# Will this change to a Trainium2 kernel pass its check?

The kernel runs 3 model parts in a row (whispd, granmoe, helium) on the 8 cores of one Trainium2 chip. It is written with Tile and Bass and kept as a source tree under src/, which a build step joins into one file. The check builds it, runs it in the instruction-level simulator with the race detector on, and compares the outputs with a reference. The source before the change passes.

## The change

~~~diff
--- a/src/schedule.py
+++ b/src/schedule.py
@@ -9,7 +9,7 @@
 from src.helium import qkv as helium_qkv
 from src.helium import tokens as helium_tokens
 from src.whispd import biases, cross_attn, cross_kv, cross_q, handover, loads, mlp, norms, out_proj, qkv, self_attn
-NORM = 28
+NORM = 20
 def emit(k):
     every = loads.weights(k) + granmoe_loads.weights(k) + helium_loads.weights(k)
     pace.set(every)
@@ -54,7 +54,6 @@
     consts.around_values(k)
     biases.keys_kept(k)
     cross_kv.keys_copied(k, 0)
-    consts.below_keys(k, 0, 4)
     cross_kv.product_values(k, 0, index)
     cross_kv.values_copied(k, 0)
     qkv.queries(k, index)
@@ -64,7 +63,7 @@
     self_attn.maxima(k)
     cross_kv.turned(k, 1, index)
     cross_kv.lifted(k, 1)
-    consts.below_keys(k, 4, 10)
+    consts.below_keys(k, 0, 4)
     warm.spin(k, 6, bank=0)
     self_attn.rows(k)
     biases.values(k)
@@ -88,8 +87,9 @@
             cross_kv.keys_copied(k, i)
         cross_kv.product_values(k, i, index)
         cross_kv.values_copied(k, i)
+        if i < 5:
+            consts.below_keys(k, 2 * i + 2, 2 * i + 4)
         if i == 2:
-            consts.below_keys(k, 10, 12)
             out_proj.seed_x(k, index)
         if i != 2:
             cross_kv.piece(k, max(i - 2, 0))
@@ -106,14 +106,14 @@
     cross_attn.emit(k, lambda: out_proj.seed_bias(k))
     cross_attn.finish(k)
     out_proj.gather(k, "heads2", t.mix_t2, t.mix_all2, ("cross.mix_t", 1))
-    warm.spin(k, 34, bank=3)
-    mlp.seed(k)
+    warm.spin(k, 44, bank=3)
     granmoe_tokens.gain(k)
     consts.emit_folds(k)
     cache.rotation(k)
     out_proj.project(k, "heads2", index, "wco", t.mix_all2)
 def feed_forward(k, index):
     warm.spin(k, NORM, bank=3)
+    mlp.seed(k)
     norms.before_mlp(k)
     tables.gelu(k)
     mlp.up(k, index)
~~~

## Review

The change moves the consts.below_keys calls, moves mlp.seed from before the gather's follow-up into feed_forward, and alters warm.spin counts and NORM. It touches the loop over cross_kv blocks and the tail with mlp.seed. This read is to show src/schedule.py from line 80 on, with the loop bounds and what follows the moved lines.

~~~text
$ cat -n src/schedule.py | sed -n '80,159p'
80	    out_proj.project(k, "heads", index, "wo", t.mix_all)
81	def source_tiles(k, index):
82	    for i in range(1, 6):
83	        if i < 5:
84	            cross_kv.turned(k, i + 1, index)
85	            cross_kv.lifted(k, i + 1)
86	        if i > 1:
87	            cross_kv.product_keys(k, i, index)
88	            cross_kv.keys_copied(k, i)
89	        cross_kv.product_values(k, i, index)
90	        cross_kv.values_copied(k, i)
91	        if i == 2:
92	            consts.below_keys(k, 10, 12)
93	            out_proj.seed_x(k, index)
94	        if i != 2:
95	            cross_kv.piece(k, max(i - 2, 0))
96	        if i == 3:
97	            cross_q.seed(k)
98	            norms.other_gains(k)
99	def cross_attention(k, index):
100	    t = k.t
101	    wait(k, k.pe, ("kv.keys", 12))
102	    warm.spin(k, 24, bank=6)
103	    norms.before_cross(k)
104	    cross_q.emit(k, index)
105	    warm.spin(k, 8, bank=6)
106	    cross_attn.emit(k, lambda: out_proj.seed_bias(k))
107	    cross_attn.finish(k)
108	    out_proj.gather(k, "heads2", t.mix_t2, t.mix_all2, ("cross.mix_t", 1))
109	    warm.spin(k, 34, bank=3)
110	    mlp.seed(k)
111	    granmoe_tokens.gain(k)
112	    consts.emit_folds(k)
113	    cache.rotation(k)
114	    out_proj.project(k, "heads2", index, "wco", t.mix_all2)
115	def feed_forward(k, index):
116	    warm.spin(k, NORM, bank=3)
117	    norms.before_mlp(k)
118	    tables.gelu(k)
119	    mlp.up(k, index)
120	    mlp.quarter(k)
121	    tables.logs(k)
122	    mlp.down(k, index)
123	    handover.scatter(k)
124	    fold.expert(k, 0, index)
125	    handover.emit(k)
126	    fold.expert(k, 1, index)
127	def granmoe(k, index):
128	    cache.zeros(k)
129	    exchange.blank_elsewhere(k, k.t.y0, k.t.y0_rest, k.t.y1, k.t.y2)
130	    granmoe_tokens.spread(k)
131	    granmoe_tokens.factor(k)
132	    tables.silu(k)
133	    handover.rows(k)
134	    experts.emit(k, index)
135	    combine.part(k)
136	def helium(k, index):
137	    tables.logs(k)
138	    combine.scatter_helium(k)
139	    cache.keys(k, 0, index)
140	    cache.keys(k, 1, index)
141	    combine.gather_helium(k)
142	    cache.keys(k, 2, index)
143	    warm.spin(k, 8, bank=4)
144	    helium_tokens.emit(k)
145	    combine.scattered(k)
146	    settle_whispd(k)
147	    helium_qkv.project(k, index)
148	    helium_qkv.rotate(k)
149	    attend.scores(k)
150	    attend.soft(k)
151	    attend.turned(k)
152	    attend.mix(k, index)
153	    combine.output(k)
154	    output.residual(k)
155	    warm.spin(k, 12, bank=7)
156	    output.emit(k, index)
157	def settle_whispd(k):
158	    within = exchange.WITHIN
159	    exchange.left(k, k.pool, ("heads", within), *((f"kv.in{n}", count) for n, count in enumerate(cross_kv.ARRIVED)), ("heads2", within), ("slices", within))
~~~

The diff calls below_keys and mlp.seed at new places and changes the counts of two warm.spin calls where they stand. This search is to show where each of them is defined and called across src.

~~~text
$ grep -rnE 'below_keys|def seed|\.seed\(|def spin|warm\.spin|NORM' src
src/schedule.py:12:NORM = 28
src/schedule.py:28:    warm.spin(k, 26, bank=3, on=k.t.turn_all)
src/schedule.py:52:    qkv.seed(k)
src/schedule.py:57:    consts.below_keys(k, 0, 4)
src/schedule.py:67:    consts.below_keys(k, 4, 10)
src/schedule.py:68:    warm.spin(k, 6, bank=0)
src/schedule.py:72:    warm.spin(k, 5, bank=0)
src/schedule.py:75:    warm.spin(k, 8, bank=3)
src/schedule.py:92:            consts.below_keys(k, 10, 12)
src/schedule.py:97:            cross_q.seed(k)
src/schedule.py:102:    warm.spin(k, 24, bank=6)
src/schedule.py:105:    warm.spin(k, 8, bank=6)
src/schedule.py:109:    warm.spin(k, 34, bank=3)
src/schedule.py:110:    mlp.seed(k)
src/schedule.py:116:    warm.spin(k, NORM, bank=3)
src/schedule.py:143:    warm.spin(k, 8, bank=4)
src/schedule.py:155:    warm.spin(k, 12, bank=7)
src/common/warm.py:1:def spin(k, count, bank=7, on=None):
src/common/consts.py:28:def below_keys(k, lo, hi):
src/common/prenorm.py:40:            warm.spin(k, 3, bank=1)
src/whispd/cross_attn.py:68:            warm.spin(k, 4, bank=6)
src/whispd/cross_attn.py:91:    warm.spin(k, 3, bank=4)
src/whispd/cross_attn.py:93:    warm.spin(k, 6, bank=4)
src/whispd/cross_q.py:8:def seed(k):
src/whispd/cross_q.py:18:                warm.spin(k, 2, bank=6)
src/whispd/handover.py:24:    warm.spin(k, 28, bank=4)
src/whispd/handover.py:37:    warm.spin(k, 50, bank=4)
src/whispd/mlp.py:10:def seed(k):
src/whispd/out_proj.py:8:def seed_x(k, index):
src/whispd/out_proj.py:14:def seed_bias(k):
src/whispd/qkv.py:10:def seed(k):
~~~

The diff, with the loop bounds of the schedule, showed that the new ranges are 0 to 4, then 4-6, 6-8, 8-10 and 10-12 for i from 1 to 4, and the search placed below_keys in src/common/consts.py line 28. This read asks what below_keys writes, on which engine and with which signals.

~~~text
$ cat -n src/common/consts.py | sed -n '1,75p'
1	from src.common.kinds import ADD, FREE, GE, NE
2	from src.common.order import wait
3	HIDDEN = -float(2**100)
4	def emit(k):
5	    t, dve, pool, d = k.t, k.dve, k.pool, k.sem("consts.dve")
6	    dve.memset(t.turn_all[:], 1.0).then_inc(k.sem("consts.warm"), 1)
7	    dve.memset(t.ident[:], 0.0)
8	    dve.memset(t.seat[0:96], 0.0)
9	    dve.memset(t.seat[96:97], 1.0)
10	    dve.memset(t.mask[:, 0:192], 0.0)
11	    dve.memset(t.mask[:, 192:288], HIDDEN)
12	    dve.memset(t.mask_t[:, 0:2, :], 0.0)
13	    dve.memset(t.mask_t[:, 2, :], HIDDEN).then_inc(d, 1)
14	    dve.memset(t.ones_col[:], 1.0)
15	    dve.memset(t.quarter[:], 0.25)
16	    for tensor, value in ((t.keys, 1.0), (t.queries, 0.0), (t.queries_c, 0.0)):
17	        dve.memset(tensor[64:128], value)
18	    dve.memset(t.ones[:], 1.0).then_inc(d, 1)
19	    wait(k, pool, ("consts.dve", 1))
20	    selects = ((t.ident[:], NE, 1, 128), (t.mask[:, 96:192], GE, 1, 96), (t.mask_t[:, 1, :], GE, -1, 96), (t.seat[0:96], NE, 1, 96))
21	    for step, (out, op, sign, n) in enumerate(selects):
22	        wait(k, pool, ("consts.pool", step))
23	        fill = 1.0 if op == NE else HIDDEN
24	        pool.affine_select(out=out, in_=out, compare_op=op, fill=fill, base=0, pattern=[[-sign, n]], channel_multiplier=sign).then_inc(k.sem("consts.pool"), 1)
25	def around_values(k):
26	    k.dve.memset(k.t.values[:, :, :, 64], 1.0)
27	    k.dve.memset(k.t.values_c[:, 0:6, 64:208], 1.0).then_inc(k.sem("consts.dve"), 1)
28	def below_keys(k, lo, hi):
29	    k.dve.memset(k.t.keys_c[64:128, lo:hi], 1.0).then_inc(k.sem("consts.below"), hi - lo)
30	def emit_folds(k):
31	    t, dve, d = k.t, k.dve, k.sem("consts.dve")
32	    with k.nc.allow_low_precision(reason="sums of one 1 and zeros"):
33	        for out, rows, n in ((t.fold24, 96, 24), (t.fold16, 128, 16), (t.fold3, 24, 3)):
34	            copies = t.ident[0:rows, 0:rows].rearrange("r (c i) -> r i c", i=n)
35	            dve.tensor_reduce(out=out[:], in_=copies, axis=FREE, op=ADD).then_inc(d, 1)
36	        dve.tensor_tensor(out=t.batch[:], in0=t.ident[0:64, 0:24], in1=t.ident[0:64, 32:56], op=ADD).then_inc(d, 1)
37	    wait(k, dve, ("consts.dve", 7))
38	    dve.memset(t.strip[:], 0.0).then_inc(d, 1)
39	    wait(k, dve, ("consts.dve", 8))
40	    dve.tensor_copy(out=t.strip[:, 168:192], in_=t.ident[0:24, 0:24]).then_inc(d, 1)
~~~

The search placed mlp.seed at src/whispd/mlp.py line 10. This read asks which engine seeds which bank, what it waits for, and which later lines use the seeded banks.

~~~text
$ cat -n src/whispd/mlp.py | sed -n '1,75p'
1	from src.common import exchange
2	from src.common.kinds import ADD, FN
3	from src.common.matmul import chain, row
4	from src.common.order import wait
5	from src.common.prenorm import ORDER, ready
6	from src.common.stream import need
7	from src.whispd.config import B_DOWN, B_UP, ROWS
8	from src.whispd.cross_kv import ARRIVED
9	from src.whispd.out_proj import HALVES
10	def seed(k):
11	    t = k.t
12	    for m in range(6):
13	        row(k.pe, _hidden(k, m), t.rows[0:1, B_UP + 128 * m : B_UP + 128 * m + 128], t.ones[0:1, 0:96], opens=m % 3 == 0)
14	    for bank, lo, hi in HALVES:
15	        row(k.pe, k.ps[6 + bank][0:ROWS, 0 : hi - lo], t.quarter[0:1, 0:96], t.rows[0:1, B_DOWN + lo : B_DOWN + hi], opens=True)
16	def _hidden(k, m):
17	    return k.ps[4 + m // 3][:, m % 3 * 96 : m % 3 * 96 + 96]
18	def up(k, index):
19	    t = k.t
20	    for i in range(6):
21	        need(k, k.pe, index, f"wup.{i}")
22	    for m in range(6):
23	        for c in ORDER:
24	            if m == 0:
25	                ready(k, k.pe, "ln_m", c)
26	            last = chain(k.pe, _hidden(k, m), [(t.wup[:, c, 128 * m : 128 * m + 128], t.h_t[:, c, 0:96])])
27	        if m % 3 == 2:
28	            last.then_inc(k.sem("mlp.up"), 1)
29	    exchange.left(k, k.act, *((f"kv.in{n}", count) for n, count in enumerate(ARRIVED)))
30	    for i in range(2):
31	        wait(k, k.act, ("mlp.up", i + 1))
32	        k.act.activation(out=t.hid_t[:, 3 * i : 3 * i + 3, :], in_=k.ps[4 + i][:, 0:288].rearrange("f (m q) -> f m q", m=3), func=FN.Gelu_apprx_tanh).then_inc(k.sem("mlp.act"), 1)
33	def quarter(k):
34	    wait(k, k.act, ("ln_m.dve", 5), ("ln_m.act", 3))
35	    for bank, lo, hi in HALVES:
36	        k.act.mul(k.t.quarter_x[:, lo:hi], k.ps[bank][0:ROWS, 0 : hi - lo], 0.25).then_inc(k.sem("mlp.quarter"), 1)
37	def down(k, index):
38	    t = k.t
39	    for i in range(6):
40	        need(k, k.pe, index, f"wdown.{i}")
41	    for bank, lo, hi in HALVES:
42	        for m in range(6):
43	            wait(k, k.pe, ("mlp.act", m // 3 + 1))
44	            last = chain(k.pe, k.ps[6 + bank][0:ROWS, 0 : hi - lo], [(t.hid_t[:, m, :], t.wdown[:, m, lo:hi])])
45	        last.then_inc(k.sem("mlp.down"), 1)
46	    for bank, lo, hi in HALVES:
47	        wait(k, k.dve, ("mlp.down", bank + 1), ("mlp.quarter", bank + 1))
48	        k.dve.tensor_tensor(out=t.part[:, lo:hi], in0=k.ps[6 + bank][0:ROWS, 0 : hi - lo], in1=t.quarter_x[:, lo:hi], op=ADD).then_inc(k.sem("mlp.part"), 1)
~~~

The schedule showed cross_kv calls around the moved below_keys but not their bodies. This read asks what cross_kv copies, lifts and waits on, and which signals its engines raise.

~~~text
$ cat -n src/whispd/cross_kv.py | sed -n '1,80p'
1	from src.common import exchange
2	from src.common.matmul import chain
3	from src.common.order import wait
4	from src.common.stream import need
5	from src.common.transpose import turn
6	from src.whispd import biases
7	from src.whispd.config import E, HEADS, WIDE
8	from src.whispd.qkv import pair_and_third
9	OWN = 6
10	PIECES = ((0, 2, 0), (2, 4, 1), (4, 5, 1), (5, 6, 1))
11	ARRIVED = [2 * exchange.ACROSS * sum(n == m for _, _, m in PIECES) for n in (0, 1)]
12	KEYS = (6, 0, 6, 5, 6, 5)
13	VALUES = (0, 2, 3, 2, 3, 2)
14	def values(t, i):
15	    return t.values_c[:, i, 0 : HEADS * WIDE].rearrange("p (h e) -> p h e", h=HEADS)
16	def turned(k, i, index):
17	    t = k.t
18	    need(k, k.pe, index, f"mem.{(0, 1, 1, 3, 3, 3)[i]}")
19	    wait(k, k.pe, ("kv.mem_t", i))
20	    turn(k.pe, [(k.pb[7][:, c * 128 : c * 128 + 128], t.mem[:, i, c:768:6]) for c in range(6)], t.ident).then_inc(k.sem("kv.turned"), 1)
21	def lifted(k, i):
22	    t = k.t
23	    wait(k, k.act, ("kv.turned", i + 1), ("kv.pv", max(i - 1, 0)))
24	    k.act.copy(out=t.mem_t[:, i % 2], in_=k.pb[7][:, 0:768].rearrange("p (c r) -> p c r", c=6)).then_inc(k.sem("kv.mem_t"), 1)
25	def product_keys(k, i, index):
26	    t, ps, mem_t = k.t, k.ps[KEYS[i]], k.t.mem_t[:, i % 2]
27	    if i == 0:
28	        need(k, k.pe, index, "wck.0")
29	    wait(k, k.pe, ("kv.keys", max(2 * i - 2, 0)), ("kv.mem_t", i + 1))
30	    for n, (out, cols) in enumerate(pair_and_third(ps, 128)):
31	        last = chain(k.pe, out, [(t.wck[:, c, cols], mem_t[:, c, :]) for c in range(6)], opens=n == 0)
32	    last.then_inc(k.sem("kv.pk"), 1)
33	def product_values(k, i, index):
34	    t, mem_t = k.t, k.t.mem_t[:, i % 2]
35	    if i == 0:
36	        need(k, k.pe, index, "wcv.0")
37	    wait(k, k.pe, ("kv.vals", max(i - 1, 0)), ("kv.mem_t", i + 1))
38	    chain(k.pe, k.ps[VALUES[i]][:, 0:192], [(mem_t[:, c, :], t.wcv[:, c, :]) for c in range(6)], opens=True).then_inc(k.sem("kv.pv"), 1)
39	def keys_copied(k, i):
40	    wait(k, k.dve, ("kv.pk", i + 1), ("bias.dve", 2))
41	    biases.keys_out(k, k.t.keys_c[0:E, i], k.ps[KEYS[i]], 0, 128, k.sem("kv.keys"))
42	def values_copied(k, i):
43	    wait(k, k.act, ("kv.pv", i + 1), *((("consts.dve", 3),) if i == 0 else ()))
44	    by_head = k.ps[VALUES[i]][:, 0:192].rearrange("r (h e) -> r h e", h=HEADS)
45	    k.act.copy(out=values(k.t, i)[:, :, 0:E], in_=by_head).then_inc(k.sem("kv.vals"), 1)
46	def piece(k, n):
47	    t, (lo, hi, count) = k.t, PIECES[n]
48	    wait(k, k.pool, ("kv.keys", 2 * hi), ("kv.vals", hi))
49	    flat = lambda ap: ap.rearrange("p i h e -> p (i h e)")
50	    exchange.across_halves(k, f"kv.in{count}", [
51	        (flat(t.keys_c[0:E, OWN + lo : OWN + hi]), flat(t.keys_c[0:E, lo:hi])),
52	        tuple(t.values_c[:, a + lo : a + hi].rearrange("p i w -> p (i w)") for a in (OWN, 0)),
53	    ])
~~~

The lines read show below_keys writes keys_c[64:128] on DVE and raises consts.below by hi-lo; mlp.seed writes banks 4 to 7 on PE without a wait. This search asks who waits for consts.below and where keys_c is used or placed.

~~~text
$ grep -rnE 'consts\.below|keys_c' src
src/schedule.py:56:    cross_kv.keys_copied(k, 0)
src/schedule.py:57:    consts.below_keys(k, 0, 4)
src/schedule.py:67:    consts.below_keys(k, 4, 10)
src/schedule.py:77:    cross_kv.keys_copied(k, 1)
src/schedule.py:88:            cross_kv.keys_copied(k, i)
src/schedule.py:92:            consts.below_keys(k, 10, 12)
src/common/consts.py:29:    k.dve.memset(k.t.keys_c[64:128, lo:hi], 1.0).then_inc(k.sem("consts.below"), hi - lo)
src/whispd/cross_attn.py:17:        wait(k, k.pe, *(((("cq.act", 2), ("kv.keys", 8), ("consts.below", 12)), (("kv.keys", 12),), ())[j]))
src/whispd/cross_attn.py:22:    chain(k.pe, bank[0:ROWS, :].rearrange("q (i r) -> q i r", i=4), [(t.queries_c[:, h, :], t.keys_c[:, 4 * j : 4 * j + 4, h, :])], opens=True).then_inc(k.sem("cross.s"), 1)
src/whispd/cross_attn.py:47:        last = k.pe.matmul(bank[:, i * 96 : i * 96 + 96], lhsT=t.keys_c[:, 4 * j + i, h, :], rhs=t.queries_c[:, h, :], start=i == 0, stop=True, skip_group_check=True)
src/whispd/cross_kv.py:39:def keys_copied(k, i):
src/whispd/cross_kv.py:41:    biases.keys_out(k, k.t.keys_c[0:E, i], k.ps[KEYS[i]], 0, 128, k.sem("kv.keys"))
src/whispd/cross_kv.py:51:        (flat(t.keys_c[0:E, OWN + lo : OWN + hi]), flat(t.keys_c[0:E, lo:hi])),
src/whispd/plan.py:43:    ("keys_c", [128, 12, 3, 128], BF16),
src/whispd/plan.py:54:OVER_KEYS, _ = lay("state", AT["keys_c"], [
src/whispd/plan.py:58:OWN, OVER_END = lay("state", AT["keys_c"] + 7680, [("own", [24, 768], BF16)])
src/granmoe/plan.py:18:assert LOW_END <= before.AT["keys_c"]
src/granmoe/plan.py:19:HIGH, HIGH_END = lay("state", before.AT["keys_c"], [
src/granmoe/plan.py:24:assert HIGH_END <= before.AT["keys_c"] + 7680
src/helium/plan.py:51:assert LOW_END <= whispd.AT["keys_c"]
~~~

The search earlier showed three spins in src/whispd/cross_attn.py but not the banks its work occupies. This read asks which banks 4 to 7 it uses, who reads them last, and what waits stand on PE.

~~~text
$ cat -n src/whispd/cross_attn.py | sed -n '1,80p'
1	from concourse import mybir
2	from src.common import exchange, softmax, warm
3	from src.common.kinds import FREE
4	from src.common.matmul import chain
5	from src.common.order import wait
6	from src.common.transpose import turn
7	from src.whispd.config import E, HEADS, ROWS, SCALE, TILES, WIDE
8	from src.whispd.cross_kv import ARRIVED, values
9	ROUNDS = 3
10	ORDER = tuple((h, j) for h in range(HEADS) for j in range(ROUNDS))
11	RING = 2
12	SHIFTED = (5, 7)
13	def scores(k, n):
14	    t, (h, j) = k.t, ORDER[n]
15	    bank = k.ps[2 + n % RING]
16	    if n < ORDER.index((0, j)) + 1:
17	        wait(k, k.pe, *(((("cq.act", 2), ("kv.keys", 8), ("consts.below", 12)), (("kv.keys", 12),), ())[j]))
18	        if j:
19	            exchange.landed(k, k.pe, f"kv.in{j - 1}", ARRIVED[j - 1])
20	    if n >= RING:
21	        wait(k, k.pe, ("cross.max", n - RING + 1))
22	    chain(k.pe, bank[0:ROWS, :].rearrange("q (i r) -> q i r", i=4), [(t.queries_c[:, h, :], t.keys_c[:, 4 * j : 4 * j + 4, h, :])], opens=True).then_inc(k.sem("cross.s"), 1)
23	    k.dve.wait_ge(k.sem("cross.s"), n + 1)
24	    at = ROUNDS * h + j
25	    softmax.negated_max(k.dve, t.neg9[:, at : at + 1], bank[0:ROWS, :]).then_inc(k.sem("cross.max"), 1)
26	    if j == ROUNDS - 1:
27	        k.dve.wait_ge(k.sem("cross.max"), n + 1)
28	        k.dve.tensor_reduce(out=t.neg[:, h : h + 1], in_=t.neg9[:, 3 * h : 3 * h + 3], axis=FREE, op=mybir.AluOpType.min).then_inc(k.sem("cross.min"), 1)
29	def max_row(k, h):
30	    t = k.t
31	    wait(k, k.pe, ("cross.min", h + 1), ("cross.row", h))
32	    src = k.ps[4][E : E + 1, h * 96 : h * 96 + 96]
33	    softmax.max_row(k.pe, src, t.neg[:, h : h + 1], t.ident).then_inc(k.sem("cross.r"), 1)
34	def row_copy(k, h):
35	    engine = k.dve if h == HEADS - 1 else k.act
36	    copy = engine.tensor_copy if h == HEADS - 1 else engine.copy
37	    engine.wait_ge(k.sem("cross.r"), h + 1)
38	    if h == HEADS - 1:
39	        engine.wait_ge(k.sem("cross.row"), h)
40	    copy(out=k.t.queries_c[E : E + 1, h, :], in_=k.ps[4][E : E + 1, h * 96 : h * 96 + 96]).then_inc(k.sem("cross.row"), 1)
41	def shifted(k, h, j):
42	    t, u = k.t, ROUNDS * h + j
43	    bank = k.ps[SHIFTED[u % 2]]
44	    wait(k, k.pe, ("cross.exp", u - 1) if u >= 2 else ("kv.vals", 6))
45	    wait(k, k.pe, ("cross.row", h + 1))
46	    for i in range(4):
47	        last = k.pe.matmul(bank[:, i * 96 : i * 96 + 96], lhsT=t.keys_c[:, 4 * j + i, h, :], rhs=t.queries_c[:, h, :], start=i == 0, stop=True, skip_group_check=True)
48	    last.then_inc(k.sem("cross.st"), 1)
49	    k.act.wait_ge(k.sem("cross.st"), u + 1)
50	    out = t.probs_c[:, h, 4 * j : 4 * j + 4, :]
51	    softmax.weights(k.act, out, bank[:, 0:384].rearrange("r (i q) -> r i q", i=4), SCALE).then_inc(k.sem("cross.exp"), 1)
52	def _mixed(k, h):
53	    return k.ps[3 if h == HEADS - 1 else 6][0:ROWS, h * WIDE : h * WIDE + WIDE]
54	def mix(k, h):
55	    t = k.t
56	    for i in range(TILES):
57	        if i % 4 == 0:
58	            wait(k, k.pe, ("cross.exp", ROUNDS * h + i // 4 + 1))
59	        last = chain(k.pe, _mixed(k, h), [(t.probs_c[:, h, i, :], values(t, i)[:, h, :])], opens=h in (0, HEADS - 1) and i == 0)
60	    if h > 0:
61	        last.then_inc(k.sem("cross.pv"), 1)
62	def emit(k, beside):
63	    for n in range(4):
64	        scores(k, n)
65	        if n == 1:
66	            beside()
67	        if n > 1:
68	            warm.spin(k, 4, bank=6)
69	    max_row(k, 0)
70	    row_copy(k, 0)
71	    scores(k, 4)
72	    shifted(k, 0, 0)
73	    scores(k, 5)
74	    shifted(k, 0, 1)
75	    shifted(k, 0, 2)
76	    scores(k, 6)
77	    max_row(k, 1)
78	    row_copy(k, 1)
79	    scores(k, 7)
80	    shifted(k, 1, 0)
~~~

The earlier lines showed that mlp.py takes HALVES from out_proj but not its banks. This read asks which banks out_proj seeds and projects into, and what its gather waits for or overwrites.

~~~text
$ cat -n src/whispd/out_proj.py | sed -n '1,60p'
1	from src.common import exchange
2	from src.common.kinds import ds
3	from src.common.matmul import chain, row
4	from src.common.order import wait
5	from src.common.stream import need
6	from src.whispd.config import B_CO, ROWS
7	HALVES = ((0, 0, 512), (1, 512, 768))
8	def seed_x(k, index):
9	    need(k, k.pe, index, "x")
10	    wait(k, k.pe, ("vec.out", 32), ("consts.pool", 4), ("bias.dve", 3), ("kv.keys", 4))
11	    x = k.t.x[:].rearrange("q p d -> q (p d)")
12	    for bank, lo, hi in HALVES:
13	        chain(k.pe, k.ps[bank][0:ROWS, 0 : hi - lo], [(k.t.seat[:], x[:, ds(k.at.pe_half + lo, hi - lo)])], opens=True)
14	def seed_bias(k):
15	    wait(k, k.pe, ("vec.mlp", 80), ("ln_c.dve", 5), ("ln_c.act", 3))
16	    for bank, lo, hi in HALVES:
17	        row(k.pe, k.ps[bank][0:ROWS, 0 : hi - lo], k.t.ones[0:1, 0:96], k.t.rows[0:1, B_CO + lo : B_CO + hi])
18	def gather(k, name, src, out, after):
19	    wait(k, k.pool, after)
20	    exchange.within_half(k, name, lambda g, member: (out[32 * g : 32 * g + 32].rearrange("p j q -> p (j q)"), src[:]))
21	def project(k, name, index, weights, mixed):
22	    w = getattr(k.t, weights)
23	    for i in range(6):
24	        need(k, k.pe, index, f"{weights}.{i}")
25	    exchange.landed(k, k.pe, name, exchange.WITHIN)
26	    for bank, lo, hi in HALVES:
27	        chain(k.pe, k.ps[bank][0:ROWS, 0 : hi - lo], [(mixed[:, j, :], w[:, j, lo:hi]) for j in range(6)]).then_inc(k.sem(name + ".pe"), 1)
28	def residual(k, name):
29	    return [(k.ps[bank][0:ROWS, 0 : hi - lo], lo, [(name + ".pe", bank + 1)]) for bank, lo, hi in HALVES]
~~~

The schedule showed norms.before_cross and norms.before_mlp but not their arguments. This read asks which banks and tiles each passes to the shared norm code.

~~~text
$ cat -n src/whispd/norms.py | sed -n '1,75p'
1	from src.common import prenorm
2	from src.common.order import wait
3	from src.common.stream import need
4	from src.whispd import config as c
5	from src.whispd.out_proj import residual
6	def _of(k, first):
7	    return k.t.gains[:, first : first + 6]
8	def _tiles(k):
9	    return [[(k.t.x[0:96, i, lo : lo + 384], lo, []) for lo in (0, 384)] for i in range(2)]
10	def statistics(k, index):
11	    need(k, k.dve, index, "x")
12	    prenorm.statistics(k, "ln_a", _tiles(k))
13	def normalize(k):
14	    prenorm.normalize(k, "ln_a", _tiles(k))
15	def first_gains(k):
16	    t = k.t
17	    k.dve.wait_ge(k.sem("vec.gain"), 32)
18	    k.dve.tensor_copy(out=t.gains[:, 0:12], in_=t.gains_in[:, 0:12]).then_inc(k.sem("gains.dve"), 1)
19	def turn_in(k):
20	    t = k.t
21	    k.dve.wait_ge(k.sem("gains.dve"), 1)
22	    k.act.wait_ge(k.sem("gains.dve"), 1)
23	    ready = [[("ln_a.dve", 8 + 2 * i), ("consts.pool", 1)] for i in range(2)]
24	    prenorm.transposed(k, "ln_a", 2, _of(k, c.GAIN_A), _of(k, c.BIAS_A), 2, t.h_t, ready)
25	def other_gains(k):
26	    wait(k, k.dve, ("vec.cross", 48), ("vec.mlp", 80))
27	    k.dve.tensor_copy(out=k.t.gains[:, 12:36], in_=k.t.gains_in[:, 12:36]).then_inc(k.sem("gains.dve"), 1)
28	    k.dve.wait_ge(k.sem("gains.dve"), 2)
29	    k.act.wait_ge(k.sem("gains.dve"), 2)
30	def before_cross(k):
31	    wait(k, k.pe, ("kv.vals", 6))
32	    prenorm.residual(k, "ln_c", residual(k, "heads"), _of(k, c.GAIN_C), _of(k, c.BIAS_C), 2, k.t.h_t[:, :, 0:96])
33	def before_mlp(k):
34	    prenorm.residual(k, "ln_m", residual(k, "heads2"), _of(k, c.GAIN_M), _of(k, c.BIAS_M), 2, k.t.h_t[:, :, 0:96])
~~~

The search showed keys_c laid in src/whispd/plan.py line 43, with overlays at lines 54 and 58, and mlp.seed reads t.rows. This read asks which tensors share bytes with rows and keys_c.

~~~text
$ cat -n src/whispd/plan.py | sed -n '1,75p'
1	from src.common import plan as shared
2	from src.common.arena import lay
3	from src.common.kinds import BF16, F32
4	STREAM, _ = lay("stream", 0, [
5	    ("wq", [128, 6, 192], BF16),
6	    ("wk", [128, 6, 192], BF16),
7	    ("wv", [128, 6, 192], BF16),
8	    ("mem", [128, 6, 768], BF16),
9	    ("wck", [128, 6, 192], BF16),
10	    ("wcv", [128, 6, 192], BF16),
11	    ("wo", [128, 6, 768], BF16),
12	    ("wcq", [128, 6, 192], BF16),
13	    ("wco", [128, 6, 768], BF16),
14	    ("wup", [128, 6, 768], BF16),
15	    ("wdown", [128, 6, 768], BF16),
16	])
17	CONSTS, CONSTS_END = lay("consts", shared.END, [
18	    ("rows", [1, 3456], BF16),
19	    ("gains_in", [128, 36], BF16),
20	    ("gains", [128, 36], F32),
21	    ("k_bias", [128, 2, 3], F32),
22	    ("v_bias", [128, 2, 192], BF16),
23	])
24	STATE, STATE_END = lay("state", 0, [
25	    ("x", [97, 2, 768], BF16),
26	    ("xn", [96, 2, 768], BF16),
27	    ("h_t", [128, 6, 192], BF16),
28	    ("ln_stats", [96, 2, 2, 6], F32),
29	    ("ln_mean", [96, 2, 2], F32),
30	    ("ln_rstd", [96, 2], F32),
31	    ("ln_shift", [96, 1], F32),
32	    ("neg", [96, 3], BF16),
33	    ("neg9", [96, 9], F32),
34	    ("inverse", [96, 3], F32),
35	    ("queries", [128, 3, 96], BF16),
36	    ("keys", [128, 3, 192], BF16),
37	    ("values", [96, 2, 3, 65], BF16),
38	    ("probs", [96, 2, 288], BF16),
39	    ("mixed", [96, 192], BF16),
40	    ("mix_t", [32, 576], BF16),
41	    ("mix_all", [128, 6, 96], BF16),
42	    ("queries_c", [128, 3, 96], BF16),
43	    ("keys_c", [128, 12, 3, 128], BF16),
44	    ("values_c", [128, 12, 208], BF16),
45	    ("mem_t", [128, 2, 6, 128], BF16),
46	    ("mix_t2", [32, 576], BF16),
47	    ("mix_all2", [128, 6, 96], BF16),
48	    ("slices", [96, 768], BF16),
49	    ("y0", [128, 768], BF16),
50	])
51	AT = {name: at for name, _, _, _, at in STATE}
52	OVER_X, _ = lay("state", AT["x"], [("probs_c", [128, 3, 12, 96], BF16)])
53	OVER_PROBS, _ = lay("state", AT["x"], [("quarter_x", [96, 768], F32)])
54	OVER_KEYS, _ = lay("state", AT["keys_c"], [
55	    ("hid_t", [128, 6, 96], BF16),
56	    ("part", [96, 768], BF16),
57	])
58	OWN, OVER_END = lay("state", AT["keys_c"] + 7680, [("own", [24, 768], BF16)])
59	AT |= {name: at for name, _, _, _, at in OVER_KEYS}
60	assert OVER_END <= AT["values_c"]
61	OVER_MEM, _ = lay("state", AT["mem_t"] + 1536, [("y0_rest", [64, 768], BF16)])
62	PLACES = STREAM + CONSTS + STATE + OWN + OVER_MEM + OVER_X + OVER_PROBS + OVER_KEYS
~~~

In the new loop of the diff, keys_copied, which waits on DVE, stands before below_keys for i from 2 to 4. cross_attn.py line 53 puts the last head's mix in bank 3, and line 80 was the last read, so the finish is still open. This read asks how emit and finish end and which waits PE meets there.

~~~text
$ cat -n src/whispd/cross_attn.py | sed -n '78,125p'
78	    row_copy(k, 1)
79	    scores(k, 7)
80	    shifted(k, 1, 0)
81	    scores(k, 8)
82	    mix(k, 0)
83	    shifted(k, 1, 1)
84	    shifted(k, 1, 2)
85	    max_row(k, 2)
86	    row_copy(k, 2)
87	    shifted(k, 2, 0)
88	    mix(k, 1)
89	    shifted(k, 2, 1)
90	    shifted(k, 2, 2)
91	    warm.spin(k, 3, bank=4)
92	    mix(k, 2)
93	    warm.spin(k, 6, bank=4)
94	def finish(k):
95	    t, d = k.t, k.sem("cross.div")
96	    by_head = lambda ap: ap.rearrange("q (h e) -> q h e", h=HEADS)
97	    two, one = slice(0, HEADS - 1), slice(HEADS - 1, HEADS)
98	    bias, at = t.v_bias[0:ROWS, 0, :], 0
99	    for n, (some, bank) in enumerate(((two, 6), (one, 3))):
100	        wait(k, k.dve, ("cross.pv", n + 1))
101	        mixed = by_head(k.ps[bank][0:ROWS, 0 : HEADS * WIDE])[:, some, :]
102	        softmax.divide(k.dve, by_head(t.mixed[:])[:, some, :], mixed, t.inverse[:, some], d, at, bias[:, E * some.start : E * some.stop])
103	        at += 1 + some.stop - some.start
104	    wait(k, k.pe, ("cross.div", at))
105	    turn(k.pe, [(k.pb[2][0:32, j * 96 : j * 96 + 96], t.mixed[:, j:192:6]) for j in range(6)], t.ident).then_inc(k.sem("cross.turned"), 1)
106	    wait(k, k.dve, ("cross.turned", 1))
107	    k.dve.tensor_copy(out=t.mix_t2[:], in_=k.pb[2][0:32, 0:576]).then_inc(k.sem("cross.mix_t"), 1)
~~~

The earlier lines left the value of E open, which fixes whether the copied rows and the memset rows 64 to 127 are disjoint. This search asks for E, ROWS and the B_ offsets in src/whispd/config.py.

~~~text
$ grep -rnE = src/whispd/config.py
1:HEADS, E, ROWS, D = 3, 64, 96, 768
2:SCALE = 0.125
3:WIDE = E + 1
4:TILES = 12
5:B_Q, B_K, B_V, B_CQ, B_CK, B_CV = (192 * i for i in range(6))
6:B_CO, B_DOWN, B_UP = (1152 + 768 * i for i in range(3))
7:GAIN_A, BIAS_A, GAIN_C, BIAS_C, GAIN_M, BIAS_M = (6 * i for i in range(6))
8:SPEC = {
~~~

E is 64 in config line 1, so keys_c rows 0 to 63 and 64 to 127 do not meet. The question left is whether the changed kernel passes.

## Verdict

1. Change: keys_c[64:128] memsets come later and in five pieces; mlp.seed moves behind project("heads2") and the NORM spins; spin counts change.
2. Count: the pieces raise consts.below by 4+2+2+2+2=12. The grep shows one wait, 12, in cross_attn.py 17, before the keys_c matmuls. Slots 0 to 11 are covered.
3. Deadlock: below_keys holds no wait. On DVE the last piece (i=4) follows other_gains and keys_copied(4), but precedes keys_copied(5), which kv.keys 12 (schedule.py 101) already needs. No new cycle.
4. Bytes: keys_copied and piece write or send keys_c[0:E], E=64 (config.py 1), disjoint from rows 64 to 127. hid_t and part lie over keys_c, but hid_t waits for mlp.up and part for mlp.down, behind PE's wait for 12.
5. PSUM, the heaviest risk: seeds fill banks 4 to 7. Earlier readers are closed by cross.exp 9, cross.row and cross.div before the turn. Between the old and new place, emit_folds works on DVE, and project uses banks 0 and 1. Spins use bank 3, and before_mlp passes bank 2 to the shared norm code. Seeds still precede mlp.up and mlp.down on PE.
6. Operands: rows lies in consts without overlays in the plan read; seed_bias on PE already waits for vec.mlp 80.
7. Spins write bank 3 after cross.div.

Forecast: passes.

## The check

~~~text
tile_stack_whispd_granmoe_helium.py: 47 modules, 1753 lines
Relative error of output 0 in the simulator: 4.685e-03
Relative error of output 1 in the simulator: 5.387e-03
Relative error of output 2 in the simulator: 6.358e-03
1 passed
~~~

## What the pass rests on

The check passed with errors of 4.685e-03, 5.387e-03 and 6.358e-03 for outputs 0 to 2, which answers the question of the verdict. This run asks how the changed kernel ends when the loop omits the below_keys piece for slots 10 and 11.

The changed kernel gives below_keys all twelve slots of keys_c, the last eight of them in the loop, and PE waits for consts.below 12 in src/whispd/cross_attn.py line 17. The pieces raise it by 4, then by 2 for each i from 1 to 4. With the bound at 4, the piece for slots 10 and 11 falls away and the sum is 4+2+2+2=10. PE should then stay at that wait before the first cross scores, and engines behind it should stop too, in a deadlock of the run.

~~~diff
--- a/src/schedule.py
+++ b/src/schedule.py
@@ -87,7 +87,7 @@
             cross_kv.keys_copied(k, i)
         cross_kv.product_values(k, i, index)
         cross_kv.values_copied(k, i)
-        if i < 5:
+        if i < 4:
             consts.below_keys(k, 2 * i + 2, 2 * i + 4)
         if i == 2:
             out_proj.seed_x(k, index)
~~~

Deadlock in the simulator, after a build that succeeds: PE waits for consts.below to reach 12 while it stands at 10, and the message likely names that semaphore or one that waits behind PE.

~~~text
tile_stack_whispd_granmoe_helium.py: 47 modules, 1753 lines
E   concourse.bass_interp.DeadlockException: Deadlock detected!
Core 7 deadlocked waiting for Sem115 (cross.mix_t), sem=0 is_ge 1 in I-10175
Core 7 deadlocked waiting for Sem115 (cross.mix_t), sem=0 is_ge 1 in I-332
Core 7 deadlocked waiting for Sem166 (cross.s), sem=0 is_ge 1 in I-9959
Core 7 deadlocked waiting for Sem170 (cross.r), sem=0 is_ge 1 in I-9993
Core 7 deadlocked waiting for Sem152 (consts.below), sem=10 is_ge 12 in I-9957
(cores stuck: [0, 1, 2, 3, 4, 5, 6, 7]; every core's waits and its program are in check.log)
1 failed
~~~

## Why

In src/schedule.py the changed kernel calls consts.below_keys for slots 0 to 3 of keys_c, then for two slots at each i from 1 to 4. Each call raises consts.below by its number of slots, so 4+2+2+2+2 gives the 12 that PE awaits in src/whispd/cross_attn.py line 17. With the bound at 4, the run deadlocked with consts.below at 10 of 12 on core 7, and all eight cores were stuck. That run bears out the count; it does not isolate whether this wait is needed to order the memsets before the cross scores, nor the new place of mlp.seed, nor the spin counts. Here pieces adding up to 12 passed, split 4, 6, 2 before the change and 4, 2, 2, 2, 2 after it, while pieces adding up to 10 left the wait for 12 unmet.

Read before the verdict: src/schedule.py:80-159, src/common/consts.py:1-75, src/whispd/mlp.py:1-75, src/whispd/cross_kv.py:1-80, src/whispd/cross_attn.py:1-80, src/whispd/out_proj.py:1-60, src/whispd/norms.py:1-75, src/whispd/plan.py:1-75, src/whispd/cross_attn.py:78-125.
